# Will this change to a Trainium2 kernel pass its check?

The kernel runs 4 model parts in a row (eva02, gmlpl, whispd, pythia410) on the 8 cores of one Trainium2 chip. It is written with Tile and Bass and kept as a source tree under src/, which a build step joins into one file. The check builds it, runs it in the instruction-level simulator with the race detector on, and compares the outputs with a reference. The source before the change passes.

## The change

~~~diff
--- a/src/common/constants.py
+++ b/src/common/constants.py
@@ -15,21 +15,16 @@
         nc.vector.tensor_copy(self.ident[:], self.ident32[:])
         nc.vector.memset(self.ones[:], 1.0)
         nc.vector.memset(self.power[:], -0.5)
-        self.picks, self.own = {}, {}
-        for a, width, at in ((16, 80, 32), (12, 12, 0), (6, 6, 0)):
+        self.picks = {}
+        for a, width, at in ((16, 80, 32), (12, 12, 0)):
             wide = zone.take(f"pick{a}", [8 * a, width], BF16)
             self.picks[a] = (wide, at)
             if width > a:
                 nc.vector.memset(wide[:], 0.0)
             with nc.allow_low_precision("0 and 1 only"):
                 nc.vector.tensor_reduce(out=wide[:, at:at + a], in_=self.ident[:8 * a, :8 * a].rearrange("p (r j) -> p j r", r=8), axis=AX.X, op=Alu.add)
-        for a in (12, 6):
-            self.own[a] = zone.take(f"own{a}", [8 * a, a], BF16)
         self.half = zone.take("half", [96, 48], BF16)
     def select(self, env):
         nc = env.nc
-        me = env.rank_on(nc.gpsimd)
-        for a, tile in self.own.items():
-            nc.gpsimd.tensor_copy(tile[:], self.ident[:8 * a, bass.ds(me * a, a)])
-        nc.gpsimd.tensor_copy(self.half[:], self.ident[:96, bass.ds(me // 4 * 48, 48)])
+        nc.gpsimd.tensor_copy(self.half[:], self.ident[:96, bass.ds(env.rank_on(nc.gpsimd) // 4 * 48, 48)])
 
--- a/src/pythia410/config.py
+++ b/src/pythia410/config.py
@@ -2,7 +2,6 @@
 D = 1024
 KT = D // 128
 B = 48
-OWN = 6
 HD = 64
 COLS = 128
 PAST = 128
--- a/src/pythia410/output.py
+++ b/src/pythia410/output.py
@@ -1,6 +1,5 @@
 from concourse.mybir import AluOpType as Alu
 from concourse.mybir import ActivationFunctionType as Act
-from src.common.own import sum_rows
 from src.common.section import wait
 from src.pythia410 import config as c
 def up(env, s, p, bank, ready, free=None):
@@ -37,13 +36,21 @@
     s.keep([a, b], p.part, env.arena.pairs[pair])
 def finish(env, s, p, k, pair):
     nc = env.nc
-    ps = env.arena.pair(pair, 512, c.OWN)
-    residual = [(k.ones[:, :c.OWN], p.brow[1]), (k.own[c.OWN][:], p.x)]
-    ticks = sum_rows(env, s, k, ps, p.land, c.OWN, 1, c.OWN, bias=p.brow[0][:], residual=residual)
+    ps, eye = env.arena.pair(pair, 512, c.B), k.ident[:c.B, :c.B]
+    ticks = []
+    for h in range(2):
+        cols = slice(h * 512, (h + 1) * 512)
+        for i in range(2):
+            nc.tensor.matmul(ps[:, h, :], lhsT=k.ones[:, :c.B], rhs=p.brow[i][:, cols], start=i == 0, stop=False)
+        nc.tensor.matmul(ps[:, h, :], lhsT=eye, rhs=p.x[:, cols], start=False, stop=False)
+    for h in range(2):
+        for r in range(8):
+            mm = nc.tensor.matmul(ps[:, h, :], lhsT=eye, rhs=p.parts[:, r, h * 512:(h + 1) * 512], start=False, stop=r == 7)
+        ticks.append(s.pe(mm))
     wait(nc.vector, ticks[0])
-    a = s.dve(nc.vector.tensor_copy(p.yown[:, 0:512], ps[:, 0, :]))
+    a = s.dve(nc.vector.tensor_copy(p.y[:, 0:512], ps[:, 0, :]))
     wait(nc.scalar, ticks[1])
-    b = s.act(nc.scalar.copy(p.yown[:, 512:1024], ps[:, 1, :]))
-    s.keep(ticks[1], p.land, p.x, *p.brow, k.picks[c.OWN][0], k.own[c.OWN], k.ones)
-    s.keep([a, b], p.yown, env.arena.pairs[pair])
+    b = s.act(nc.scalar.copy(p.y[:, 512:1024], ps[:, 1, :]))
+    s.keep(ticks[1], p.parts, p.x, *p.brow, k.ident, k.ones)
+    s.keep([a, b], p.y, env.arena.pairs[pair])
 
--- a/src/pythia410/plan.py
+++ b/src/pythia410/plan.py
@@ -29,6 +29,9 @@
         vec = [(n, s("pythia410_" + n), 128) for n in ("g_a", "b_a", "g_m", "b_m", "b_up")]
         self.cols = Columns(env, zone, "p", 6, vec)
         assert zone.at <= env.whisp_kept
+        zone.rewind(env.whisp_kept)
+        self.parts = t("p_parts", [c.B, 8, c.D])
+        assert zone.at <= env.whisp_outputs
         zone.rewind(env.whisp_outputs)
         self.wup = t("p_wup", [128, c.KT, c.FF])
         self.wdown = t("p_wdown", [128, c.FK, c.D])
@@ -37,11 +40,10 @@
         zone.rewind(env.main_free)
         t = zone.take
         self.part = t("p_part", [c.B, c.D])
-        self.land = t("p_land", [c.B, 1, c.D])
+        self.xn = t("p_xn", [c.B, c.D])
         assert zone.at <= env.whisp_y[0]
         zone.rewind(env.whisp_y[1])
         self.x = t("p_x", [c.B, c.D])
-        self.xn = t("p_xn", [c.B, c.D])
         self.ln = NormBuffers(zone, "p_ln", c.B, c.D, k.power)
         self.rt = t("p_rt", [c.B, 4, 4, c.ROT], F32)
         self.qkv = t("p_qkv", [c.B, 3, c.COLS])
@@ -53,6 +55,5 @@
         self.pn = t("p_pn", [1, 2 * c.B])
         self.new = t("p_new", [128, c.B], F32)
         self.mixt = t("p_mixt", [128, c.B])
-        self.yown = t("p_yown", [c.OWN, c.D])
         self.y = t("p_y", [c.B, c.D])
 
--- a/src/pythia410/project.py
+++ b/src/pythia410/project.py
@@ -4,21 +4,14 @@
 from src.common.section import wait
 from src.common.warm import warm
 from src.pythia410 import config as c
-def enter(env, s, p, k, y, pair, free=None):
+def enter(env, s, p, k, y):
     nc = env.nc
-    ps = env.arena.pair(pair, 512, c.B)
-    pick = k.ident[:96, 48:96]
-    wait(nc.tensor, free)
-    t0 = s.pe(nc.tensor.matmul(ps[:, 0, :], lhsT=pick, rhs=y[:, 0:512], start=True, stop=True))
-    nc.tensor.matmul(ps[:, 1, 0:256], lhsT=pick, rhs=y[:, 512:768], start=True, stop=True)
-    t1 = s.pe(nc.tensor.matmul(ps[:, 1, 256:512], lhsT=pick, rhs=y[:, 0:256], start=True, stop=True))
-    t = row_stats(env, s, p.ln, [(ps[:, h, :], tick) for h, tick in enumerate((t0, t1))], c.EPS)
-    for h in range(2):
-        wait(nc.scalar, p.ln.read[h])
-        copied = s.act(nc.scalar.copy(p.x[:, h * 512:(h + 1) * 512], ps[:, h, :]))
-    done = row_apply(env, s, p.ln, p.xn[:], p.x[:], [t, copied])
-    s.keep(t1, y)
-    s.keep(copied, env.arena.pairs[pair])
+    nc.gpsimd.tensor_copy(p.x[:, 768:1024], y[:, 0:256])
+    again = s.pool(nc.gpsimd.tensor_copy(p.x[:, 512:768], y[:, 512:768]))
+    t = s.dve(nc.vector.tensor_copy(p.x[:, 0:512], y[:, 0:512]))
+    t = row_stats(env, s, p.ln, [(p.x[:, 0:512], t), (p.x[:, 512:1024], again)], c.EPS)
+    done = row_apply(env, s, p.ln, p.xn[:], p.x[:], t)
+    s.keep([s.now("dve"), again], y)
     s.keep(done, p.x)
     return done
 def activations(env, s, p, k, banks, ready, free=None):
--- a/src/pythia410/steps.py
+++ b/src/pythia410/steps.py
@@ -6,7 +6,7 @@
 def tokens(env, k, p, y, idle=0, pieces=1):
     with Section(env, "pythia_in") as s:
         env.fill.idle(s, idle, pieces)
-        u = project.enter(env, s, p, k, y, 0)
+        u = project.enter(env, s, p, k, y)
         warm(env, s, k, 8)
         prime(env, s, k, Act.Gelu_apprx_tanh)
         ha, hm = project.activations(env, s, p, k, (4, 6), u)
--- a/src/schedule.py
+++ b/src/schedule.py
@@ -100,54 +100,52 @@
         m.scatter(eb.part[:], a=16)
     with meet(env, "a", w.pays[:], env.y1[0:2]) as m:
         whisp.cross_attend(env, k, w)
-        m.scatter(w.pay[:], "R (S a) n -> S a R n", a=wc.OWN)
+        m.gather(w.pay[:], STATS)
         gmlp.finish(env, k, g, "a", ea.out, 1)
         m.gather(ga.out[:], TO_DRAM, a=16)
     gmlp.store(env, ga)
     pload.keys(env, q, stream, pcache.CHUNKS, after=w.fm)
-    with meet(env, "a", w.xn[:]) as m:
-        whisp.join(env, k, w)
-        m.gather(w.xn2[:], whisp.TO_ALL)
     with meet(env, "b", gb.rows[:], env.y0[2:5]) as m:
         eva.finish(env, k, e, "b", 1)
         gmlp.norm_rows(env, g, "b", eb.out)
         m.gather(gb.xn[:], SPREAD, a=16)
         m.gather(eb.out[:], TO_DRAM, a=16)
+    pload.values(env, q, stream)
+    pload.rows(env, q, stream)
+    with meet(env, "a", w.parts[:]) as m:
+        whisp.join(env, k, w)
+        m.gather(w.pd[:], STATS)
+    whisp.other_half(env, w)
     pcache.clear(env, q)
-    pload.values(env, q, stream, after=w.cmixt)
-    pload.rows(env, q, stream)
     pload.ffn_weights(env, q, stream)
     pcache.pieces(env, q, k, env.fill, pcache.CHUNKS)
-    with meet(env, "a", w.land[:, 0, :]) as m:
-        whisp.feed_forward(env, k, w)
-        m.scatter(w.pd[:], whisp.TO_OWNERS, a=wc.OWN)
     eva.store(env, eb)
     with meet(env, "b", gb.st_all[:]) as m:
         gmlp.project_in(env, k, g, "b")
         m.gather(gb.st_rows[:], STATS)
-    with meet(env, "a", w.y[:]) as m:
-        whisp.finish(env, k, w)
-        m.gather(w.y2own[:], whisp.TO_ALL)
-    gmlp.project_main(env, k, g, "b")
+    whisp.finish(env, k, w, 1)
     pcache.tables(env, q)
     eva.columns(env, k, q.cols)
     eva.pieces(env, len(env.fill.left))
+    with meet(env, "a", w.parts[:]) as m:
+        m.gather(w.pd0[:], STATS)
+    gmlp.project_main(env, k, g, "b")
     with meet(env, "b", gb.land[:]) as m:
         gmlp.mix(env, k, g, "b")
         gmlp.partials(env, k, g, "b")
         m.scatter(gb.part[:], a=16)
-    with meet(env, "a", q.land[:, 0, :]) as m:
-        pythia.tokens(env, k, q, w.y)
-        m.scatter(q.part[:], whisp.TO_OWNERS, a=pc.OWN)
+    whisp.finish(env, k, w, 0)
+    whisp.store(env, w, 1)
+    whisp.store(env, w, 0)
+    with meet(env, "a", q.parts[:]) as m:
+        pythia.tokens(env, k, q, w.y[1])
+        m.gather(q.part[:], STATS)
     with meet(env, "b", env.y1[2:4]) as m:
         gmlp.finish(env, k, g, "b", eb.out, 1)
         m.gather(gb.out[:], TO_DRAM, a=16)
-    whisp.store(env, w)
-    with meet(env, "a", q.y[:]) as m:
-        pythia.finish(env, k, q)
-        m.gather(q.yown[:], whisp.TO_ALL)
+    pythia.finish(env, k, q)
+    pythia.store(env, q)
     gmlp.store(env, gb)
-    pythia.store(env, q)
 def run(tc, ins, outs):
     env = Env(tc, ins, outs, ZONES)
     nc = env.nc
--- a/src/whispd/cross_attention.py
+++ b/src/whispd/cross_attention.py
@@ -48,7 +48,7 @@
     neg, tot = stats[:, :, :, 0:3], stats[:, :, :, 3:6]
     view = lambda i, n: p.fm[:, i, :n * 12].rearrange("p (i j s) -> p i j s", i=n, j=4)
     low, w, den = view(0, 1), view(1, 2), view(2, 1)
-    both = [c.OWN, 2, 4, 3]
+    both = [c.T, 2, 4, 3]
     def dve(inst):
         t = s.dve(inst)
         wait(nc.vector, t)
@@ -62,7 +62,7 @@
     dve(nc.vector.reciprocal(p.fm[:, 3, :12], p.fm[:, 2, :12]))
     dve(nc.vector.tensor_tensor(out=w, in0=w, in1=view(3, 1).to_broadcast(both), op=Alu.mult))
     for i in range(2):
-        share = p.fm[:, 1, i * 12:(i + 1) * 12].rearrange("p (j h) -> p j h", j=4).unsqueeze(3).to_broadcast([c.OWN, 4, 3, 64])
+        share = p.fm[:, 1, i * 12:(i + 1) * 12].rearrange("p (j h) -> p j h", j=4).unsqueeze(3).to_broadcast([c.T, 4, 3, 64])
         heads = p.pays[:, 4 * i:4 * i + 4, :c.COLS // 2].bitcast(BF16).rearrange("p j (h e) -> p j h e", h=3)
         t = s.dve(nc.vector.tensor_tensor(out=p.cmix[:, i, :].rearrange("p (j h e) -> p j h e", j=4, h=3), in0=heads, in1=share, op=Alu.mult))
     wait(nc.vector, t)
@@ -71,13 +71,13 @@
     return done
 def turn_mix(env, s, p, k, bank, ready, free=None):
     nc = env.nc
-    ps = env.arena.bank16(bank, c.KT * c.OWN).rearrange("p (k t) -> p k t", k=c.KT)
+    ps = env.arena.bank16(bank, c.KT * c.T).rearrange("p (k t) -> p k t", k=c.KT)
     wait(nc.tensor, ready, free)
     for kt in range(c.KT):
-        tr = nc.tensor.transpose(ps[:, kt, :], p.cmix[:, 0, kt * 128:(kt + 1) * 128], k.ident[:c.OWN, :c.OWN])
+        tr = nc.tensor.transpose(ps[:, kt, :], p.cmix[:, 0, kt * 128:(kt + 1) * 128], k.ident[:c.T, :c.T])
     t = s.pe(tr)
     wait(nc.vector, t)
-    u = s.dve(nc.vector.tensor_copy(p.cmixt[:], ps))
+    u = s.dve(nc.vector.tensor_copy(p.mixt[:], ps))
     s.keep(t, p.cmix, k.ident)
     s.keep(u, *env.arena.homes([bank]))
     return u
--- a/src/whispd/ffn.py
+++ b/src/whispd/ffn.py
@@ -15,21 +15,42 @@
     s.keep(t, p.ht, p.wup)
     s.keep(out[-1], p.cols.cols)
     return out
-def down_partial(env, s, p, pair, ready, free=None):
+def down_partial(env, s, p, pair, half, out, ready, free=None):
     nc = env.nc
-    ps = env.arena.pair(pair, 384, c.T)
+    ps = env.arena.pair(pair, 384, c.HALF)
     wait(nc.tensor, free)
     ticks = []
     for h in range(2):
         for m in range(c.FK):
             wait(nc.tensor, ready[m] if h == 0 else None)
-            mm = nc.tensor.matmul(ps[:, h, :], lhsT=p.hid[:, m, :], rhs=p.wdown[:, m, h * 384:(h + 1) * 384], start=m == 0, stop=m == c.FK - 1)
+            mm = nc.tensor.matmul(ps[:, h, :], lhsT=p.hid[:, m, half * c.HALF:(half + 1) * c.HALF], rhs=p.wdown[:, m, h * 384:(h + 1) * 384], start=m == 0, stop=m == c.FK - 1)
         ticks.append(s.pe(mm))
     wait(nc.vector, ticks[0])
-    a = s.dve(nc.vector.tensor_copy(p.pd[:, 0:384], ps[:, 0, :]))
+    a = s.dve(nc.vector.tensor_copy(out[:, 0:384], ps[:, 0, :]))
     wait(nc.scalar, ticks[1])
-    b = s.act(nc.scalar.copy(p.pd[:, 384:768], ps[:, 1, :]))
+    b = s.act(nc.scalar.copy(out[:, 384:768], ps[:, 1, :]))
     s.keep(ticks[-1], p.hid, p.wdown)
-    s.keep([a, b], p.pd, env.arena.pairs[pair])
+    s.keep([a, b], out, env.arena.pairs[pair])
+    return [a, b]
+def finish(env, s, p, k, pair, half, free=None):
+    nc, pick = env.nc, k.ident[:c.T, half * c.HALF:(half + 1) * c.HALF]
+    ps = env.arena.pair(pair, 384, c.HALF)
+    wait(nc.tensor, free)
+    ticks = []
+    for h in range(2):
+        cols = slice(h * 384, (h + 1) * 384)
+        nc.tensor.matmul(ps[:, h, :], lhsT=k.ones[:, :c.HALF], rhs=p.brow[2][:, cols], start=True, stop=False)
+        for part in (p.oh, p.ol):
+            nc.tensor.matmul(ps[:, h, :], lhsT=pick, rhs=part[:, cols], start=False, stop=False)
+    for h in range(2):
+        for r in range(8):
+            mm = nc.tensor.matmul(ps[:, h, :], lhsT=k.ident[:c.HALF, :c.HALF], rhs=p.parts[:, r, h * 384:(h + 1) * 384], start=False, stop=r == 7)
+        ticks.append(s.pe(mm))
+    wait(nc.vector, ticks[0])
+    a = s.dve(nc.vector.tensor_copy(p.y[half][:, 0:384], ps[:, 0, :]))
+    wait(nc.scalar, ticks[1])
+    b = s.act(nc.scalar.copy(p.y[half][:, 384:768], ps[:, 1, :]))
+    s.keep(ticks[-1], p.oh, p.ol, p.brow[2], p.parts, k.ident, k.ones)
+    s.keep([a, b], p.y[half], env.arena.pairs[pair])
     return [a, b]
 
--- a/src/whispd/plan.py
+++ b/src/whispd/plan.py
@@ -12,18 +12,21 @@
         self.wcq = t("w_wcq", [128, c.KT, c.COLS])
         self.wup = t("w_wup", [128, c.KT, c.FF])
         self.wdown = t("w_wdown", [128, c.FK, c.D])
+        self.brow = [None, None, t("w_brow2", [1, c.D])]
+        env.whisp_parts = a["side"].at
         self.ckt = [t(f"w_ckt{g}", [n, c.SRC]) for g, (_, n) in enumerate(c.GROUPS)]
         self.cv = t("w_cv", [128, c.ST, c.COLS])
         self.bv = t("w_bv", [1, 2, c.COLS])
-        self.brow = [t(f"w_brow{i}", [1, c.D]) for i in range(3)]
+        self.brow[:2] = [t(f"w_brow{i}", [1, c.D]) for i in range(2)]
         self.mask = t("w_mask", [c.T, c.T])
-        self.pay = t("w_pay", [c.T, c.PAY], F32)
-        at = a["side"].at
-        self.pd = t("w_pd", [c.T, c.D])
-        self.y2own = t("w_y2own", [c.OWN, c.D])
-        a["side"].rewind(at)
         self.hi = t("w_hi", [c.T, c.D])
         self.lo = t("w_lo", [c.T, c.D])
+        at = a["side"].at
+        a["side"].rewind(env.whisp_parts)
+        self.parts = t("w_parts", [c.HALF, 8, c.D])
+        assert a["side"].at <= at
+        a["side"].rewind(at)
+        self.pay = t("w_pay", [c.T, c.PAY], F32)
         at = env.whisp_outputs = a["side"].at
         self.mem = t("w_mem", [128, c.ST, c.D])
         self.memt = t("w_memt", [128, c.KT, c.SRC])
@@ -46,18 +49,20 @@
         at = zone.at
         self.mix = t("w_mix", [c.HALF, c.COLS])
         zone.rewind(at)
-        self.pays = t("w_pays", [c.OWN, 8, c.PAY], F32)
+        self.pays = t("w_pays", [c.T, 8, c.PAY], F32)
+        zone.rewind(at)
+        self.pd0 = t("w_pd0", [c.HALF, c.D])
         zone.rewind(at)
         self.x0 = t("w_x0", [c.OWN, c.D])
         self.y1 = t("w_y1", [c.OWN, c.D])
-        self.xn2 = t("w_xn2", [c.OWN, c.D])
-        at = zone.at
-        self.y = t("w_y", [c.T, c.D])
-        env.whisp_y = at, zone.at
-        zone.rewind(at)
+        self.pd = t("w_pd", [c.HALF, c.D])
+        start = zone.at
+        self.y = [t(f"w_yh{i}", [c.HALF, c.D]) for i in range(2)]
+        env.whisp_y = start, zone.at
+        zone.rewind(start)
         self.xb = t("w_xb", [c.T, c.D])
         self.xn = t("w_xn", [c.T, c.D])
-        self.ln = [NormBuffers(zone, f"w_ln{i}", n, c.D, k.power) for i, n in enumerate((c.T, c.T, c.OWN))]
+        self.ln = [NormBuffers(zone, f"w_ln{i}", n, c.D, k.power) for i, n in enumerate((c.T, c.T, c.T))]
         self.ht = t("w_ht", [128, c.KT, c.T])
         self.q = [t(f"w_q{g}", [n, c.T]) for g, (_, n) in enumerate(c.GROUPS)]
         self.kt = [t(f"w_kt{g}", [n, c.T]) for g, (_, n) in enumerate(c.GROUPS)]
@@ -67,10 +72,9 @@
         self.p = t("w_p", [c.HALF, c.HEADS, c.T])
         self.pt = t("w_pt", [c.T, c.HEADS, c.HALF])
         self.mixt = t("w_mixt", [128, c.KT, c.T])
-        self.cmixt = t("w_cmixt", [128, c.KT, c.OWN])
-        self.oh = t("w_oh", [c.OWN, c.D])
-        self.ol = t("w_ol", [c.OWN, c.D])
-        self.fm = t("w_fm", [c.OWN, 4, 24], F32)
+        self.oh = t("w_oh", [c.T, c.D])
+        self.ol = t("w_ol", [c.T, c.D])
+        self.fm = t("w_fm", [c.T, 4, 24], F32)
         zone = env.arena["wave_a"]
         t, start = zone.take, env.block_diagonal
         zone.rewind(start)
@@ -78,7 +82,7 @@
         zone.rewind(start)
         self.cp = [t(f"w_cp{h}", [c.T, c.SRC]) for h in range(2)]
         zone.rewind(start)
-        self.cmix = t("w_cmix", [c.OWN, 2, c.D])
+        self.cmix = t("w_cmix", [c.T, 2, c.D])
         self.cpt = [t(f"w_cpt{h}", [128, c.ST, c.T]) for h in range(2)]
         zone.rewind(start)
 
--- a/src/whispd/steps.py
+++ b/src/whispd/steps.py
@@ -1,8 +1,7 @@
 from concourse.mybir import ActivationFunctionType as Act
 from src.common.norm import row_norm
-from src.common.own import sum_rows
-from src.common.section import Section, wait
-from src.common.warm import prime, warm
+from src.common.section import Section
+from src.common.warm import prime
 from src.whispd import config as c
 from src.whispd import cross_attention, enter, ffn, self_attention
 from src.whispd.block import back, heads_t, norm_sum, turn
@@ -45,39 +44,25 @@
         env.fill.idle(s, idle, pieces)
         prime(env, s, k, Act.Exp)
         t = cross_attention.join(env, s, p)
+        u = cross_attention.turn_mix(env, s, p, k, 4, t)
+        ps, eye = a.pair(0, 384, c.T), k.ident[:c.T, :c.T]
+        ticks = back(env, s, k, ps, c.T, p.mixt, p.wco, p.brow[1], [(eye, p.hi), (eye, p.lo)], u)
+        s.keep(ticks[-1], p.mixt, p.wco, p.brow[1], p.hi, p.lo, k.ident, k.ones)
+        t, low = norm_sum(env, s, p.ln[2], ps, ticks, p.oh, p.ol, p.xn)
         env.fill.idle(s, 6)
-        u = cross_attention.turn_mix(env, s, p, k, 4, t)
-        ps = a.pair(0, 384, c.OWN)
-        mine = k.own[c.OWN][:]
-        ticks = back(env, s, k, ps, c.OWN, p.cmixt, p.wco, p.brow[1], [(mine, p.hi), (mine, p.lo)], u)
-        s.keep(ticks[-1], p.cmixt, p.wco, p.brow[1], p.hi, p.lo, k.own[c.OWN], k.ones)
-        t, low = norm_sum(env, s, p.ln[2], ps, ticks, p.oh, p.ol, p.xn2)
-        env.fill.idle(s, 6)
-        s.keep(t, p.xn2)
         s.keep(low, a.pairs[0])
-def feed_forward(env, k, p, idle=0, pieces=1):
-    with Section(env, "whisp_ffn") as s:
-        env.fill.idle(s, idle, pieces)
-        ready = turn(env, s, p, k, p.xn, p.ht, (4, 6), "g_m", "b_m", None)
+        ready = turn(env, s, p, k, p.xn, p.ht, (4, 6), "g_m", "b_m", t)
         s.keep(s.now("pe"), p.xn)
         prime(env, s, k, Act.Gelu_apprx_tanh)
-        hid = ffn.up(env, s, p, (0, 1, 2), ready)
-        warm(env, s, k, 2)
-        ffn.down_partial(env, s, p, 2, hid, ready)
-        s.keep(hid, env.arena.pairs[0], env.arena.pairs[1])
-def finish(env, k, p, idle=0, pieces=1):
-    nc, a = env.nc, env.arena
+        hid = ffn.up(env, s, p, (2, 3, 0), [ready, low])
+        ffn.down_partial(env, s, p, 2, 1, p.pd, hid, ready)
+        s.keep(hid, a.pairs[0], a.pairs[1], p.hid)
+def other_half(env, p):
+    with Section(env, "whisp_half") as s:
+        ffn.down_partial(env, s, p, 2, 0, p.pd0, [None] * c.FK)
+def finish(env, k, p, half):
     with Section(env, "whisp_out") as s:
-        env.fill.idle(s, idle, pieces)
-        ps = a.pair(0, 384, c.OWN)
-        eye = k.ident[:c.OWN, :c.OWN]
-        ticks = sum_rows(env, s, k, ps, p.land, c.OWN, 1, c.OWN, bias=p.brow[2][:], residual=[(eye, p.oh), (eye, p.ol)])
-        s.keep(ticks[-1], p.land, p.oh, p.ol, p.brow[2], k.picks[c.OWN][0], k.ident, k.ones)
-        wait(nc.vector, ticks[0])
-        x = s.dve(nc.vector.tensor_copy(p.y2own[:, 0:384], ps[:, 0, :]))
-        wait(nc.scalar, ticks[1])
-        y = s.act(nc.scalar.copy(p.y2own[:, 384:768], ps[:, 1, :]))
-        s.keep([x, y], p.y2own, a.pairs[0])
-def store(env, p):
-    env.nc.sync.dma_start(out=env.outs[2][:, :], in_=p.y[:])
+        ffn.finish(env, s, p, k, 1, half)
+def store(env, p, half):
+    env.nc.sync.dma_start(out=env.outs[2][half * c.HALF:(half + 1) * c.HALF, :], in_=p.y[half][:])
 
~~~

## Review

The diff replaces several scatters with gathers that use the STATS pattern; w.pay, w.pd, w.pd0 and q.part are sent through them, and w.pays, w.parts and q.parts receive. Which schedule lines use meet, gather, scatter, STATS and TO_OWNERS before the change?

~~~text
$ grep -rnE 'def (meet|gather|scatter|keep|norm_sum|back|now|row_norm|row_stats|row_apply)\b|STATS|TO_ALL|TO_OWNERS|whisp_(kept|outputs|y|parts)|main_free|with meet|zone\.rewind' src
src/gmlpl/plan.py:4:from src.common.norm import NormBuffers, STATS
src/gmlpl/plan.py:43:        self.vst = t(f"g_vst_{w}", [128, n, STATS], F32)
src/gmlpl/plan.py:44:        self.st_rows = t(f"g_str_{w}", [n * STATS, 128], F32)
src/gmlpl/plan.py:45:        self.st_all = t(f"g_sta_{w}", [n * STATS, 8, 128], F32)
src/schedule.py:5:from src.common.exchange import SPREAD, STATS, meet
src/schedule.py:44:    with meet(env, "a", ea.land[:]) as m:
src/schedule.py:48:    with meet(env, "a", ea.rows[:]) as m:
src/schedule.py:52:    with meet(env, "b", eb.land[:]) as m:
src/schedule.py:55:    with meet(env, "a", ea.st_all[:]) as m:
src/schedule.py:57:        m.gather(ea.st_rows[:], STATS)
src/schedule.py:59:    with meet(env, "b", eb.rows[:]) as m:
src/schedule.py:62:    with meet(env, "a", ea.land[:]) as m:
src/schedule.py:67:    with meet(env, "a", ga.rows[:], env.y0[0:2]) as m:
src/schedule.py:74:    with meet(env, "a", ga.st_all[:]) as m:
src/schedule.py:76:        m.gather(ga.st_rows[:], STATS)
src/schedule.py:81:    with meet(env, "b", eb.st_all[:]) as m:
src/schedule.py:83:        m.gather(eb.st_rows[:], STATS)
src/schedule.py:84:    with meet(env, "a", w.land[:, 0, :], ga.land[:]) as m:
src/schedule.py:86:        m.scatter(g.part3[:], whisp.TO_OWNERS, a=wc.OWN)
src/schedule.py:89:    with meet(env, "a", w.xb[:]) as m:
src/schedule.py:91:        m.gather(w.y1[:], whisp.TO_ALL)
src/schedule.py:94:    with meet(env, "a", w.mg[:]) as m:
src/schedule.py:96:        m.gather(w.mix[:], STATS)
src/schedule.py:98:    with meet(env, "b", eb.land[:]) as m:
src/schedule.py:101:    with meet(env, "a", w.pays[:], env.y1[0:2]) as m:
src/schedule.py:108:    with meet(env, "a", w.xn[:]) as m:
src/schedule.py:110:        m.gather(w.xn2[:], whisp.TO_ALL)
src/schedule.py:111:    with meet(env, "b", gb.rows[:], env.y0[2:5]) as m:
src/schedule.py:121:    with meet(env, "a", w.land[:, 0, :]) as m:
src/schedule.py:123:        m.scatter(w.pd[:], whisp.TO_OWNERS, a=wc.OWN)
src/schedule.py:125:    with meet(env, "b", gb.st_all[:]) as m:
src/schedule.py:127:        m.gather(gb.st_rows[:], STATS)
src/schedule.py:128:    with meet(env, "a", w.y[:]) as m:
src/schedule.py:130:        m.gather(w.y2own[:], whisp.TO_ALL)
src/schedule.py:135:    with meet(env, "b", gb.land[:]) as m:
src/schedule.py:139:    with meet(env, "a", q.land[:, 0, :]) as m:
src/schedule.py:141:        m.scatter(q.part[:], whisp.TO_OWNERS, a=pc.OWN)
src/schedule.py:142:    with meet(env, "b", env.y1[2:4]) as m:
src/schedule.py:146:    with meet(env, "a", q.y[:]) as m:
src/schedule.py:148:        m.gather(q.yown[:], whisp.TO_ALL)
(84 lines in all)
~~~

The grep put the imports of STATS and meet at src/schedule.py:5, from src.common.exchange; the printed lines show no definition. How does src/common/exchange.py collect, order and read back the transfers, and what shape does STATS expect of a sender of 48 rows?

~~~text
$ cat -n src/common/exchange.py | sed -n '1,80p'
1	from contextlib import contextmanager
2	from src.common.env import GROUPS
3	SCATTER = "R (S a) b n -> S (R a) b n"
4	SPREAD = "R (b a) n -> S (R a) b n"
5	STATS = "R p f -> S p R f"
6	class Meeting:
7	    def __init__(self, cc, dsts):
8	        self.cc, self.left = cc, list(zip(dsts, cc.sems))
9	    def send(self, src, **word):
10	        dst, sem = self.left.pop(0)
11	        inc = self.cc.remote_dma_broadcast_einops(dst, src, remote_sem=sem, **word)
12	        self.cc.wait_inc(sem, inc, acquire=[dst])
13	    def gather(self, src, pattern, **sizes):
14	        self.send(src, repeat=pattern, sizes=sizes or None)
15	    def scatter(self, src, pattern=SCATTER, **sizes):
16	        self.send(src, rearrange=pattern, sizes=sizes)
17	@contextmanager
18	def meet(env, stream, *dsts):
19	    with env.tc.collective(replica_groups=GROUPS, shared_outs=list(dsts), sems=len(dsts), stream=stream) as cc:
20	        yield Meeting(cc, dsts)
~~~

exchange.py lines 5 to 20: STATS lands eight senders as p, R, f, and the collective is given its destinations ahead of the body of the with. The diff opens meet on w.parts around whisp.join, which reads p.hi, p.lo and p.brow[1] from the zone w.parts overlays. Which tiles, sizes and rewinds stand in src/whispd/plan.py before the change?

~~~text
$ cat -n src/whispd/plan.py | sed -n '1,80p'
1	from src.common.arena import BF16, F32
2	from src.common.columns import Columns
3	from src.common.norm import NormBuffers
4	from src.whispd import config as c
5	class Plan:
6	    def __init__(self, env, k):
7	        a, s = env.arena, env.src
8	        t = a["side"].take
9	        self.wckv = t("w_wckv", [128, c.KT, 2, c.COLS])
10	        self.wqkv = t("w_wqkv", [128, c.KT, 3, c.COLS])
11	        env.whisp_kept = a["side"].at
12	        self.wcq = t("w_wcq", [128, c.KT, c.COLS])
13	        self.wup = t("w_wup", [128, c.KT, c.FF])
14	        self.wdown = t("w_wdown", [128, c.FK, c.D])
15	        self.ckt = [t(f"w_ckt{g}", [n, c.SRC]) for g, (_, n) in enumerate(c.GROUPS)]
16	        self.cv = t("w_cv", [128, c.ST, c.COLS])
17	        self.bv = t("w_bv", [1, 2, c.COLS])
18	        self.brow = [t(f"w_brow{i}", [1, c.D]) for i in range(3)]
19	        self.mask = t("w_mask", [c.T, c.T])
20	        self.pay = t("w_pay", [c.T, c.PAY], F32)
21	        at = a["side"].at
22	        self.pd = t("w_pd", [c.T, c.D])
23	        self.y2own = t("w_y2own", [c.OWN, c.D])
24	        a["side"].rewind(at)
25	        self.hi = t("w_hi", [c.T, c.D])
26	        self.lo = t("w_lo", [c.T, c.D])
27	        at = env.whisp_outputs = a["side"].at
28	        self.mem = t("w_mem", [128, c.ST, c.D])
29	        self.memt = t("w_memt", [128, c.KT, c.SRC])
30	        end = a["side"].at
31	        a["side"].rewind(at)
32	        self.wo = t("w_wo", [128, c.KT, c.D])
33	        self.wco = t("w_wco", [128, c.KT, c.D])
34	        assert a["side"].at == end
35	        self.hid = t("w_hid", [128, c.FK, c.T])
36	        self.land = t("w_land", [c.T, 1, c.D])
37	        vec = [(n, s("whispd_" + n), 128) for n in ("g_a", "b_a", "g_c", "b_c", "g_m", "b_m", "b_up")]
38	        for n in ("b_q", "b_k", "b_cq", "b_ck"):
39	            vec += [(f"{n}{g}", env.ins["whispd_" + n][x:x + m], m) for g, (x, m) in enumerate(c.GROUPS)]
40	        self.cols = Columns(env, a["side"], "w", 6, vec)
41	        self.tokens(env, k)
42	    def tokens(self, env, k):
43	        zone = env.arena["main"]
44	        zone.rewind(env.main_free)
45	        t = zone.take
46	        at = zone.at
47	        self.mix = t("w_mix", [c.HALF, c.COLS])
48	        zone.rewind(at)
49	        self.pays = t("w_pays", [c.OWN, 8, c.PAY], F32)
50	        zone.rewind(at)
51	        self.x0 = t("w_x0", [c.OWN, c.D])
52	        self.y1 = t("w_y1", [c.OWN, c.D])
53	        self.xn2 = t("w_xn2", [c.OWN, c.D])
54	        at = zone.at
55	        self.y = t("w_y", [c.T, c.D])
56	        env.whisp_y = at, zone.at
57	        zone.rewind(at)
58	        self.xb = t("w_xb", [c.T, c.D])
59	        self.xn = t("w_xn", [c.T, c.D])
60	        self.ln = [NormBuffers(zone, f"w_ln{i}", n, c.D, k.power) for i, n in enumerate((c.T, c.T, c.OWN))]
61	        self.ht = t("w_ht", [128, c.KT, c.T])
62	        self.q = [t(f"w_q{g}", [n, c.T]) for g, (_, n) in enumerate(c.GROUPS)]
63	        self.kt = [t(f"w_kt{g}", [n, c.T]) for g, (_, n) in enumerate(c.GROUPS)]
64	        self.v = t("w_v", [c.T, c.COLS])
65	        self.neg = t("w_neg", [c.T, c.HEADS], F32)
66	        self.sum = t("w_sum", [c.T, c.HEADS], F32)
67	        self.p = t("w_p", [c.HALF, c.HEADS, c.T])
68	        self.pt = t("w_pt", [c.T, c.HEADS, c.HALF])
69	        self.mixt = t("w_mixt", [128, c.KT, c.T])
70	        self.cmixt = t("w_cmixt", [128, c.KT, c.OWN])
71	        self.oh = t("w_oh", [c.OWN, c.D])
72	        self.ol = t("w_ol", [c.OWN, c.D])
73	        self.fm = t("w_fm", [c.OWN, 4, 24], F32)
74	        zone = env.arena["wave_a"]
75	        t, start = zone.take, env.block_diagonal
76	        zone.rewind(start)
77	        self.mg = t("w_mg", [c.HALF, 8, c.COLS])
78	        zone.rewind(start)
79	        self.cp = [t(f"w_cp{h}", [c.T, c.SRC]) for h in range(2)]
80	        zone.rewind(start)
~~~

The plan in the diff sizes w_parts, w_ckt, w_cv, w_bv, w_mask, w_hi and w_lo through constants of src/whispd/config.py and gives w.pays c.T rows. What values do these constants have there?

~~~text
$ grep -rnE '^[A-Z_, ]+ ?=' src/whispd
src/whispd/config.py:3:D = 768
src/whispd/config.py:4:KT = D // 128
src/whispd/config.py:5:T = 96
src/whispd/config.py:6:HALF = 48
src/whispd/config.py:7:OWN = 12
src/whispd/config.py:8:HEADS = 3
src/whispd/config.py:9:HD = 64
src/whispd/config.py:10:COLS = HEADS * HD
src/whispd/config.py:11:GROUPS = ((0, 128), (128, 64))
src/whispd/config.py:12:SRC = 768
src/whispd/config.py:13:ST = SRC // 128
src/whispd/config.py:14:FF = 384
src/whispd/config.py:15:FK = FF // 128
src/whispd/config.py:16:PAY = COLS // 2 + 6
src/whispd/config.py:17:EPS = 1e-5
src/whispd/config.py:18:MASK = -1e30
src/whispd/config.py:19:ON_ACT = (4, 5)
src/whispd/config.py:20:SHARDS = {"whispd_w_up": (None, ALL8), "whispd_b_up": (ALL8,), "whispd_w_down": (ALL8, None), "whispd_mem": ("core_a", None)}
src/whispd/steps.py:9:TO_OWNERS = "R (S a) n -> S (R a) n"
src/whispd/steps.py:10:TO_ALL = "R a n -> S (R a) n"
~~~

In the plan in the diff, with T = 96, D = SRC = 768: from whisp_parts ckt takes 3072, cv 2304, bv 768, two brows 3072, mask 192, so w_hi starts at 9408 and w_lo at 10944, while w_parts spans 8*768*2 = 12288 bytes. It overlays brow1, hi and lo. Where does the library define collective and its claim of shared_outs?

~~~text
$ grep -rnE 'shared_outs|def collective|def remote_dma_broadcast_einops|def wait_inc' lib/concourse
(library or docs, not printed)
~~~

The grep listed a shared_outs field at lib/concourse/tile.py 692 and a method collective_wait_slots at lib/concourse/tile_rust.pyi 695; it did not show when a slot is claimed. As w_parts overlays w_hi, w_lo and brow1, whose reads lie in the body, do the stub lines state that the claim waits at entry for the releases of the old occupants?

~~~text
$ cat -n lib/concourse/tile_rust.pyi | sed -n '655,734p'
(library or docs, not printed)
~~~

The stub lines state slot functions for semaphores and not when destinations are claimed. The same grep put a function named collective at lib/concourse/kernels/custom_comms/integration.py 7088 and the shared_outs field at lib/concourse/tile.py 692. What do lines 640 to 719 of tile.py say of the signal that tells peers a destination is free, and of its place against the body?

~~~text
$ cat -n lib/concourse/tile.py | sed -n '640,719p'
(library or docs, not printed)
~~~

tile.py lines 687 to 695 name the last semaphore of an entry barrier, the barrier's signals, and a wait for that semaphore, which the transfer verbs add, once in a basic block; when those signals may fire against body reads is still open. The diff reads p.hi, p.lo and brow1 in whisp.join through back of src/whispd/block.py, and norm_sum follows it. What do those functions wait on and keep?

~~~text
$ cat -n src/whispd/block.py | sed -n '1,75p'
1	from concourse.mybir import AluOpType as Alu
2	from concourse.mybir import ActivationFunctionType as Act
3	from src.common.norm import row_apply, row_stats
4	from src.common.section import wait
5	from src.whispd import config as c
6	def halves(t):
7	    return t.rearrange("p (h n) -> p h n", h=2)
8	def turn(env, s, p, k, src, dst, banks, gain, bias, ready, free=None):
9	    nc, rows = env.nc, src.shape[0]
10	    wait(nc.tensor, ready, free)
11	    out = []
12	    for kts, bank, on_act in ((tuple(kt for kt in range(c.KT) if kt not in c.ON_ACT), banks[0], False), (c.ON_ACT, banks[1], True)):
13	        ps = env.arena.bank16(bank, len(kts) * rows).rearrange("p (k r) -> p k r", r=rows)
14	        for i, kt in enumerate(kts):
15	            tr = nc.tensor.transpose(ps[:, i, :], src[:, kt * 128:(kt + 1) * 128], k.ident[:rows, :rows])
16	        t = s.pe(tr)
17	        wait(nc.scalar if on_act else nc.vector, t)
18	        for i, kt in enumerate(kts):
19	            if on_act:
20	                u = s.act(nc.scalar.activation(out=dst[:, kt, :], in_=ps[:, i, :], func=Act.Identity, scale=p.cols(gain, kt), bias=p.cols(bias, kt)))
21	            else:
22	                u = s.dve(nc.vector.tensor_scalar(out=dst[:, kt, :], in0=ps[:, i, :], scalar1=p.cols(gain, kt), scalar2=p.cols(bias, kt), op0=Alu.mult, op1=Alu.add))
23	            out.append(u)
24	        s.keep(u, *env.arena.homes([bank]), p.cols.cols)
25	    s.keep(t, k.ident)
26	    return out
27	def norm_sum(env, s, buf, ps, ticks, hi, lo, xn):
28	    nc = env.nc
29	    t = row_stats(env, s, buf, [(ps[:, h, :], ticks[h]) for h in range(2)], c.EPS)
30	    wait(nc.scalar, buf.read)
31	    high = s.act(nc.scalar.copy(halves(hi[:]), ps))
32	    done = row_apply(env, s, buf, halves(xn[:]), ps, [t, high])
33	    low = s.dve(nc.vector.tensor_tensor(out=halves(lo[:]), in0=ps, in1=halves(hi[:]), op=Alu.subtract))
34	    s.keep(low, hi, lo)
35	    return done, low
36	def heads_t(env, s, p, dst, w, ht, banks, name, scale=1.0, cols=None, ready=None, free=None):
37	    nc, n = env.nc, ht.shape[2]
38	    out = []
39	    wait(nc.tensor, free, ready)
40	    for g, (x, m) in enumerate(c.GROUPS):
41	        ps = env.arena.bank(banks[g], n, m)
42	        for kt in range(c.KT):
43	            mm = nc.tensor.matmul(ps, lhsT=w[:, kt, x:x + m], rhs=ht[:, kt, :], start=kt == 0, stop=kt == c.KT - 1)
44	        wait(nc.vector, s.pe(mm))
45	        src = ps if cols is None else ps[:, cols]
46	        t = s.dve(nc.vector.tensor_scalar(out=dst[g][:, :src.shape[-1]], in0=src, scalar1=p.cols(f"{name}{g}"), scalar2=scale, op0=Alu.add, op1=Alu.mult))
47	        s.keep(t, *env.arena.homes([banks[g]]))
48	        out.append(t)
49	    return out
50	def back(env, s, k, ps, rows, at, w, row, residuals, ready, free=None):
51	    nc = env.nc
52	    wait(nc.tensor, free)
53	    ticks = []
54	    for h in range(2):
55	        cols = slice(h * 384, (h + 1) * 384)
56	        nc.tensor.matmul(ps[:, h, :], lhsT=k.ones[:, :rows], rhs=row[:, cols], start=True, stop=False)
57	        for lhs, rhs in residuals:
58	            nc.tensor.matmul(ps[:, h, :], lhsT=lhs, rhs=rhs[:, cols], start=False, stop=False)
59	    wait(nc.tensor, ready)
60	    for h in range(2):
61	        cols = slice(h * 384, (h + 1) * 384)
62	        for kt in range(c.KT):
63	            mm = nc.tensor.matmul(ps[:, h, :], lhsT=at[:, kt, :], rhs=w[:, kt, cols], start=False, stop=kt == c.KT - 1)
64	        ticks.append(s.pe(mm))
65	    return ticks
~~~

block.py lines 50 to 58: back reads row, hi and lo as moving operands on nc.tensor; norm_sum (block.py 27 to 35) keeps its own arguments hi and lo, which are p.oh and p.ol in join. Any order between these reads and w_parts comes from outside back. In src/common/section.py, imported in the diff, how do sections declare reads to Tile, and what do keep, now and wait on nested lists do?

~~~text
$ cat -n src/common/section.py | sed -n '1,80p'
1	from collections import namedtuple
2	Tick = namedtuple("Tick", "line n")
3	class Line:
4	    def __init__(self, tc, name, step=1):
5	        self.sem, self.step, self.n = tc.alloc_semaphore(name), step, 0
6	    def mark(self, inst):
7	        inst.then_inc(self.sem, self.step)
8	        self.n += self.step
9	        return Tick(self, self.n)
10	    @property
11	    def now(self):
12	        return Tick(self, self.n)
13	def flat(ticks):
14	    for t in ticks:
15	        if isinstance(t, (list, tuple)) and not isinstance(t, Tick):
16	            yield from flat(t)
17	        elif t is not None:
18	            yield t
19	def wait(engine, *ticks):
20	    top = {}
21	    for t in flat(ticks):
22	        if t.n > top.get(t.line, 0):
23	            top[t.line] = t.n
24	    for line, n in top.items():
25	        engine.wait_ge(line.sem, n)
26	class Section:
27	    def __init__(self, env, name):
28	        self.env, self.name, self.done = env, name, {}
29	        self.lines, self.kept, self.bank7 = env.lines, {}, None
30	    def __enter__(self):
31	        for line in self.lines.values():
32	            line.n = 0
33	        self.guard = self.env.tc.tile_critical(name=self.name, done=self.done)
34	        self.guard.__enter__()
35	        return self
36	    def __exit__(self, *error):
37	        if error[0] is None:
38	            for (_, line), (tensor, n) in self.kept.items():
39	                self.done.setdefault((line.sem, n), []).append(tensor[:])
40	            for line in self.lines.values():
41	                if line.n:
42	                    self.done.setdefault((line.sem, line.n), [])
43	        return self.guard.__exit__(*error)
44	    def pe(self, inst):
45	        return self.lines["pe"].mark(inst)
46	    def act(self, inst):
47	        return self.lines["act"].mark(inst)
48	    def dve(self, inst):
49	        return self.lines["dve"].mark(inst)
50	    def pool(self, inst):
51	        return self.lines["pool"].mark(inst)
52	    def now(self, name):
53	        return self.lines[name].now
54	    def keep(self, ticks, *tensors):
55	        for tick in flat([ticks]):
56	            for tensor in tensors:
57	                key = tensor.name, tick.line
58	                if tick.n > self.kept.get(key, (None, 0))[1]:
59	                    self.kept[key] = tensor, tick.n
~~~

section.py lines 26 to 42: each section is one tile_critical whose done map lists the kept tensors under semaphore values. Whether w_parts counts as a successor of w_hi and w_lo or as the same bytes is not shown there. In src/common/arena.py, imported at plan.py line 1, how does take register a tile that lies over others, and how does it bound a rewound zone?

~~~text
$ cat -n src/common/arena.py | sed -n '1,80p'
1	from concourse import mybir
2	BF16, F32, U8 = mybir.dt.bfloat16, mybir.dt.float32, mybir.dt.uint8
3	WIDTH = {BF16: 2, F32: 4, U8: 1}
4	BASE = 16512
5	TOP = 229312
6	HOME = (0, 0, 1, 1, 2, 2, 3, 4)
7	class Zone:
8	    def __init__(self, nc, name, start, end):
9	        self.nc, self.name, self.start, self.end, self.at, self.high = nc, name, start, end, start, start
10	    def take(self, name, shape, dtype=BF16):
11	        size = WIDTH[dtype]
12	        for n in shape[1:]:
13	            size *= n
14	        size = (size + 31) // 32 * 32
15	        assert self.at + size <= self.end, f"zone {self.name}: {name} needs {size} bytes, {self.end - self.at} left"
16	        tensor = self.nc.alloc_sbuf_tensor_at(name, list(shape), dtype, offset=self.at)
17	        self.at += size
18	        self.high = max(self.high, self.at)
19	        return tensor
20	    def rewind(self, to=None):
21	        self.at = self.start if to is None else to
22	class Arena:
23	    def __init__(self, nc, zones):
24	        self.nc = nc
25	        assert nc.sbuf_base <= BASE
26	        self.slab = nc.alloc_sbuf_tensor("arena", [128, TOP - nc.sbuf_base], U8)
27	        at, self.zones = BASE, {}
28	        for name, size in zones:
29	            self.zones[name] = Zone(nc, name, at, at + size)
30	            at += size
31	        assert at <= TOP, f"zones reach {at - TOP} bytes past the end"
32	        self.pairs = [nc.alloc_psum_tensor(f"banks{i}", [128, 1 + (i < 3), 512], F32) for i in range(5)]
33	    def __getitem__(self, name):
34	        return self.zones[name]
35	    def span(self, name, first, last):
36	        self.zones[name] = Zone(self.nc, name, self.zones[first].start, self.zones[last].end)
37	        return self.zones[name]
38	    def homes(self, banks):
39	        return [self.pairs[i] for i in sorted({HOME[b] for b in banks})]
40	    def bank(self, i, n=512, rows=128):
41	        return self.pairs[HOME[i]][:rows, i % 2 if i < 6 else 0, :n]
42	    def bank16(self, i, n=1024, rows=128):
43	        return self.pairs[HOME[i]][:].bitcast(BF16)[:rows, i % 2 if i < 6 else 0, :n]
44	    def pair(self, i, n=512, rows=128):
45	        return self.pairs[i][:rows, :, :n]
~~~

arena.py lines 10 to 19: take calls alloc_sbuf_tensor_at at a fixed offset, so w_parts and w_hi, w_lo, w_brow1 share bytes without a tile slot. The deciding matter is the entry barrier of meet. What do the pages in docs/ say of shared_outs, of when the signals of that barrier fire, and of reads of the destination's bytes in the body?

~~~text
$ grep -rnE 'shared_outs|entry barrier|tc\.collective|alloc_sbuf_tensor_at' docs
(library or docs, not printed)
~~~

The grep pointed to docs/trainium-docs/programming-models/02-tile.md 87 and 154: for a critical section with done=, outside its body and at its edges, tensors that alloc_sbuf_tensor_at put on shared bytes under different names (a handle that the kernel builds itself aside) are ordered as if their accesses overlapped in one tensor; and, in a list on pools that lie on the bytes of released pools, a signal that lets other cores write a tile has to name that tile, in its release=, in the synchronizes= that remote_sem_update also takes, or in shared_outs. Open is whether that signal waits for body reads. Do lines 561 to 639 of lib/concourse/tile.py say which accesses the entry barrier follows?

~~~text
$ cat -n lib/concourse/tile.py | sed -n '561,639p'
(library or docs, not printed)
~~~

The docstring at lines 604 to 639 of tile.py has lines that describe a ready signal on the Pool queue that waits by slots and arrivals; they do not state that it waits for body reads. With join inside meet, reads of w_brow1, w_hi and w_lo follow that signal in program order. Does the check report a data race on these bytes?

## Verdict

1. The diff replaces owner sums with gathers of eight partials into w.parts and q.parts and opens meet(w.parts) before whisp.join.
2. Placement (plan.py 15-27, config.py, arena.py 10-19): from whisp_parts, ckt 3072, cv 2304, bv 768 give 6144; two brows 3072, 9216; mask 192, 9408; hi 9408-10944; lo 10944-12480. w.parts spans 48 rows and 8*768*2 = 12288 bytes, so it shares bytes with brow1 (7680-9216), hi and lo. The assert 12288 <= 12480 passes; it keeps w.parts off w_pay, not off brow1, hi and lo.
3. Before, the meet around join received into w.xn, and hi and lo had separate bytes from it and from w.land.
4. Now exchange.py 18-20 enters the collective with w.parts before the body. back (block.py 54-58) then reads brow1, hi and lo on nc.tensor. The meet stands ahead of join in program order, so the ready signal likely waits for earlier accesses, not for these later reads.
5. A faster core that has received the ready signals can finish its join and send w.pd into w.parts while a slower core still reads. The wait_inc comes after the send (exchange.py 11-12) and cannot order them. This weighs most: data race.
6. q.parts, 16384 bytes from whisp_kept, also covers brow2 and the first 3328 bytes of w.parts, but its meet opens after both whisp.finish calls; pythia.tokens in the diff does not read those bytes.
7. Still open: pload.values without after, and the nested ready list in ffn.up; neither was read.

Forecast: data race.

## The check

~~~text
tile_stack_eva02_gmlpl_whispd_pythia410.py: 48 modules, 2359 lines
E   concourse.bass_interp.WorkerRaceCondition: Worker process crashed during simulation: 1 (exit code 1), 2 (exit code 1), 3 (exit code 1), 4 (exit code 1), 5 (exit code 1), 6 (exit code 1), 7 (exit code 1)
E   Worker 1 raised bass_rust.RaceCondition: Multi-core race on timed_kernel/w_parts_266: prior op issued by core 0, current op issued by core 7 (detected on core 0)
E   WRITE(timed_kernel/w_parts_266) without proper synchronization with prior op READ(timed_kernel/w_lo_265) which is core 0 PE instruction #960, but this WRITE is only synchronized with core 0 PE instructions through #947.
E   Prior Instruction I-2768 :  PE Matmult out=[dt.float32@banks0_set:[[1024, 96], [1, 384]]] in=[dt.bfloat16@timed_kernel/w_lo_265_set:[[768, 96], [1, 384]], dt.bfloat16@timed_kernel/ident_96_set:[[128, 96], [1, 96]]] start_tensor_calc=False stop_tensor_calc=False tile_size=(128, 128) tile_position=(0, 0)  layer=timed_kernel
E   Current Instruction I-2880 :  PL RemoteDMABroadcastHostgenTriggerAnt wait:S[monotonic_255]>=R[Pool_monotonic_255_cnt] out=[dt.bfloat16@timed_kernel/w_parts_266_set:[[6144, 48], [1, 6144]]] in=[dt.bfloat16@timed_kernel/w_pd_281_set:[[768, 48], [1, 768]]] contiguous_bytes=1536 remote_sem=120 remote_sem_name=collective_3_88 local_sem_update=SyncUpdate(sync_type='semaphore', id=130, ant_name='DMAHOSTGEN3_88', update_mode='sem-add-imm', update_value=16, update_reg=None) src_stride_d=0 src_stride_i=262144 src_stride_j=0 dst_stride_s=1536 dst_stride_i=262144 dst_stride_j=0 dim_i=48 dim_j=1 dst_shared=False cce=0 cce_dtype=0 replica_group_size=8 port_peer_only=False  layer=timed_kernel
E   Prior READ AP: PhysicalAccessPattern(ap=[[768, 96], [1, 384]], offset=0, dtype=dt.bfloat16, dynamic_ap_info=None, memref='timed_kernel/w_lo_265', memsetref='timed_kernel/w_lo_265_set', shape_register=None, bass_ap=None)
E   Current WRITE AP: PhysicalAccessPattern(ap=[[6144, 48], [1, 768]], offset=5376, dtype=dt.bfloat16, dynamic_ap_info=None, memref='timed_kernel/w_parts_266', memsetref='timed_kernel/w_parts_266_set', shape_register=None, bass_ap=None)
E   Shadow view of prior READ:1620
E   Shadow view of current WRITE:1756
E   Prior Instruction Traceback:
E     File "test_sim_stack_eva02_gmlpl_whispd_pythia410.py", line 1161, in test_tile_stack_eva02_gmlpl_whispd_pythia410
E       _rtest()
E     File "test_sim_stack_eva02_gmlpl_whispd_pythia410.py", line 867, in test_tile_stack_eva02_gmlpl_whispd_pythia410
E       _ret = tile_stack_eva02_gmlpl_whispd_pythia410_kernel(tc, ins, outs)
E     File "src/main.py:9, in tile_stack_eva02_gmlpl_whispd_pythia410_kernel
E       schedule__run(tc, ins, outs)
E     File "src/schedule.py:161, in schedule__run
E       schedule__program(env, k, stream, e, g, w, q)
E     File "src/schedule.py:116, in schedule__program
E       whispd_steps__join(env, k, w)
E     File "src/whispd/steps.py:49, in whispd_steps__join
E       ticks = whispd_block__back(env, s, k, ps, whispd_config__T, p.mixt, p.wco, p.brow[1], [(eye, p.hi), (eye, p.lo)], u)
E     File "src/whispd/block.py:58, in whispd_block__back
E       nc.tensor.matmul(ps[:, h, :], lhsT=lhs, rhs=rhs[:, cols], start=False, stop=False)
E   Current Instruction Traceback:
E     File "test_sim_stack_eva02_gmlpl_whispd_pythia410.py", line 1161, in test_tile_stack_eva02_gmlpl_whispd_pythia410
E       _rtest()
E     File "test_sim_stack_eva02_gmlpl_whispd_pythia410.py", line 867, in test_tile_stack_eva02_gmlpl_whispd_pythia410
E       _ret = tile_stack_eva02_gmlpl_whispd_pythia410_kernel(tc, ins, outs)
E     File "src/main.py:9, in tile_stack_eva02_gmlpl_whispd_pythia410_kernel
E       schedule__run(tc, ins, outs)
E     File "src/schedule.py:161, in schedule__run
E       schedule__program(env, k, stream, e, g, w, q)
E     File "src/schedule.py:117, in schedule__program
E       m.gather(w.pd[:], common_exchange__STATS)
E     File "src/common/exchange.py:14, in gather
E       self.send(src, repeat=pattern, sizes=sizes or None)
E     File "src/common/exchange.py:11, in send
E       inc = self.cc.remote_dma_broadcast_einops(dst, src, remote_sem=sem, **word)
E     File "concourse/tile.py", line 989, in remote_dma_broadcast_einops
E     File "concourse/bass.py", line 830, in remote_dma_broadcast_einops
E   (The other workers' errors are in this exception's `raised`, and on stderr.)
1 failed
~~~

## Finding the cause

The check answered yes: RaceCondition, core 7 writes w_parts while the PE read of w_lo by core 0 at block.py 58 is unordered. The trace also passes schedule.py 116 and 117, so a cure may be to end the reads before the collective opens. How do lines 95 to 152 of the changed src/schedule.py order join, the meets and the loads around it?

~~~text
$ cat -n src/schedule.py | sed -n '95,152p'
95	        whisp.self_attend(env, k, w)
96	        m.gather(w.mix[:], STATS)
97	    pload.attention_weights(env, q, stream, after=w.mixt)
98	    with meet(env, "b", eb.land[:]) as m:
99	        eva.down(env, k, e, "b")
100	        m.scatter(eb.part[:], a=16)
101	    with meet(env, "a", w.pays[:], env.y1[0:2]) as m:
102	        whisp.cross_attend(env, k, w)
103	        m.gather(w.pay[:], STATS)
104	        gmlp.finish(env, k, g, "a", ea.out, 1)
105	        m.gather(ga.out[:], TO_DRAM, a=16)
106	    gmlp.store(env, ga)
107	    pload.keys(env, q, stream, pcache.CHUNKS, after=w.fm)
108	    with meet(env, "b", gb.rows[:], env.y0[2:5]) as m:
109	        eva.finish(env, k, e, "b", 1)
110	        gmlp.norm_rows(env, g, "b", eb.out)
111	        m.gather(gb.xn[:], SPREAD, a=16)
112	        m.gather(eb.out[:], TO_DRAM, a=16)
113	    pload.values(env, q, stream)
114	    pload.rows(env, q, stream)
115	    with meet(env, "a", w.parts[:]) as m:
116	        whisp.join(env, k, w)
117	        m.gather(w.pd[:], STATS)
118	    whisp.other_half(env, w)
119	    pcache.clear(env, q)
120	    pload.ffn_weights(env, q, stream)
121	    pcache.pieces(env, q, k, env.fill, pcache.CHUNKS)
122	    eva.store(env, eb)
123	    with meet(env, "b", gb.st_all[:]) as m:
124	        gmlp.project_in(env, k, g, "b")
125	        m.gather(gb.st_rows[:], STATS)
126	    whisp.finish(env, k, w, 1)
127	    pcache.tables(env, q)
128	    eva.columns(env, k, q.cols)
129	    eva.pieces(env, len(env.fill.left))
130	    with meet(env, "a", w.parts[:]) as m:
131	        m.gather(w.pd0[:], STATS)
132	    gmlp.project_main(env, k, g, "b")
133	    with meet(env, "b", gb.land[:]) as m:
134	        gmlp.mix(env, k, g, "b")
135	        gmlp.partials(env, k, g, "b")
136	        m.scatter(gb.part[:], a=16)
137	    whisp.finish(env, k, w, 0)
138	    whisp.store(env, w, 1)
139	    whisp.store(env, w, 0)
140	    with meet(env, "a", q.parts[:]) as m:
141	        pythia.tokens(env, k, q, w.y[1])
142	        m.gather(q.part[:], STATS)
143	    with meet(env, "b", env.y1[2:4]) as m:
144	        gmlp.finish(env, k, g, "b", eb.out, 1)
145	        m.gather(gb.out[:], TO_DRAM, a=16)
146	    pythia.finish(env, k, q)
147	    pythia.store(env, q)
148	    gmlp.store(env, gb)
149	def run(tc, ins, outs):
150	    env = Env(tc, ins, outs, ZONES)
151	    nc = env.nc
152	    env.y0 = nc.dram_tensor("y0_all", [ec.SLOTS, 128, ec.D], dt.bfloat16)
~~~

The schedule lines show where join sits, and the message names w_parts and w_lo, which the plan takes from the side zone. Do lines 8 to 60 of the changed src/whispd/plan.py confirm that w_brow1, w_hi and w_lo lie under w_parts, and is there room to lie elsewhere?

~~~text
$ cat -n src/whispd/plan.py | sed -n '8,60p'
8	        t = a["side"].take
9	        self.wckv = t("w_wckv", [128, c.KT, 2, c.COLS])
10	        self.wqkv = t("w_wqkv", [128, c.KT, 3, c.COLS])
11	        env.whisp_kept = a["side"].at
12	        self.wcq = t("w_wcq", [128, c.KT, c.COLS])
13	        self.wup = t("w_wup", [128, c.KT, c.FF])
14	        self.wdown = t("w_wdown", [128, c.FK, c.D])
15	        self.brow = [None, None, t("w_brow2", [1, c.D])]
16	        env.whisp_parts = a["side"].at
17	        self.ckt = [t(f"w_ckt{g}", [n, c.SRC]) for g, (_, n) in enumerate(c.GROUPS)]
18	        self.cv = t("w_cv", [128, c.ST, c.COLS])
19	        self.bv = t("w_bv", [1, 2, c.COLS])
20	        self.brow[:2] = [t(f"w_brow{i}", [1, c.D]) for i in range(2)]
21	        self.mask = t("w_mask", [c.T, c.T])
22	        self.hi = t("w_hi", [c.T, c.D])
23	        self.lo = t("w_lo", [c.T, c.D])
24	        at = a["side"].at
25	        a["side"].rewind(env.whisp_parts)
26	        self.parts = t("w_parts", [c.HALF, 8, c.D])
27	        assert a["side"].at <= at
28	        a["side"].rewind(at)
29	        self.pay = t("w_pay", [c.T, c.PAY], F32)
30	        at = env.whisp_outputs = a["side"].at
31	        self.mem = t("w_mem", [128, c.ST, c.D])
32	        self.memt = t("w_memt", [128, c.KT, c.SRC])
33	        end = a["side"].at
34	        a["side"].rewind(at)
35	        self.wo = t("w_wo", [128, c.KT, c.D])
36	        self.wco = t("w_wco", [128, c.KT, c.D])
37	        assert a["side"].at == end
38	        self.hid = t("w_hid", [128, c.FK, c.T])
39	        self.land = t("w_land", [c.T, 1, c.D])
40	        vec = [(n, s("whispd_" + n), 128) for n in ("g_a", "b_a", "g_c", "b_c", "g_m", "b_m", "b_up")]
41	        for n in ("b_q", "b_k", "b_cq", "b_ck"):
42	            vec += [(f"{n}{g}", env.ins["whispd_" + n][x:x + m], m) for g, (x, m) in enumerate(c.GROUPS)]
43	        self.cols = Columns(env, a["side"], "w", 6, vec)
44	        self.tokens(env, k)
45	    def tokens(self, env, k):
46	        zone = env.arena["main"]
47	        zone.rewind(env.main_free)
48	        t = zone.take
49	        at = zone.at
50	        self.mix = t("w_mix", [c.HALF, c.COLS])
51	        zone.rewind(at)
52	        self.pays = t("w_pays", [c.T, 8, c.PAY], F32)
53	        zone.rewind(at)
54	        self.pd0 = t("w_pd0", [c.HALF, c.D])
55	        zone.rewind(at)
56	        self.x0 = t("w_x0", [c.OWN, c.D])
57	        self.y1 = t("w_y1", [c.OWN, c.D])
58	        self.pd = t("w_pd", [c.HALF, c.D])
59	        start = zone.at
60	        self.y = [t(f"w_yh{i}", [c.HALF, c.D]) for i in range(2)]
~~~

The message names a read, of w_lo, that back issues inside whisp.join. If join moves ahead of the collective, the ready signal likely follows the ticks that join keeps for those tensors. Which ticks does join in the changed src/whispd/steps.py keep for p.brow, p.hi and p.lo?

~~~text
$ cat -n src/whispd/steps.py | sed -n '12,70p'
12	        env.fill.idle(s, idle, pieces)
13	        enter.own_rows(env, s, p, k, bias, pair)
14	def self_attend(env, k, p, idle=0, pieces=1):
15	    with Section(env, "whisp_self") as s:
16	        env.fill.idle(s, idle, pieces)
17	        env.fill.idle(s, 7)
18	        t = row_norm(env, s, [p.ln[0]], [(p.xb[:], p.xn[:], None)], c.EPS)
19	        s.keep(t, p.xb)
20	        ready = turn(env, s, p, k, p.xn, p.ht, (4, 6), "g_a", "b_a", t)
21	        s.keep(ready, p.xn)
22	        prime(env, s, k, Act.Exp)
23	        got = self_attention.project(env, s, p, k, ready)
24	        self_attention.attend(env, s, p, k, *got)
25	def cross_attend(env, k, p, idle=0, pieces=1):
26	    a = env.arena
27	    with Section(env, "whisp_cross") as s:
28	        env.fill.idle(s, idle, pieces)
29	        u = self_attention.turn_mix(env, s, p, k, 5)
30	        ps = a.pair(0, 384, c.T)
31	        ticks = back(env, s, k, ps, c.T, p.mixt, p.wo, p.brow[0], [(k.ident[:c.T, :c.T], p.xb)], u)
32	        s.keep(ticks[-1], p.mixt, p.wo, p.brow[0], p.xb, k.ones)
33	        t, low = norm_sum(env, s, p.ln[1], ps, ticks, p.hi, p.lo, p.xn)
34	        env.fill.idle(s, 6)
35	        ready = turn(env, s, p, k, p.xn, p.ht, (4, 6), "g_c", "b_c", t)
36	        s.keep(ready, p.xn)
37	        prime(env, s, k, Act.Exp)
38	        qs = heads_t(env, s, p, p.q, p.wcq, p.ht, (2, 3), "b_cq", 0.125, ready=ready)
39	        s.keep(s.now("pe"), p.wcq, p.ht)
40	        cross_attention.attend(env, s, p, k, [qs, low])
41	def join(env, k, p, idle=0, pieces=1):
42	    a = env.arena
43	    with Section(env, "whisp_join") as s:
44	        env.fill.idle(s, idle, pieces)
45	        prime(env, s, k, Act.Exp)
46	        t = cross_attention.join(env, s, p)
47	        u = cross_attention.turn_mix(env, s, p, k, 4, t)
48	        ps, eye = a.pair(0, 384, c.T), k.ident[:c.T, :c.T]
49	        ticks = back(env, s, k, ps, c.T, p.mixt, p.wco, p.brow[1], [(eye, p.hi), (eye, p.lo)], u)
50	        s.keep(ticks[-1], p.mixt, p.wco, p.brow[1], p.hi, p.lo, k.ident, k.ones)
51	        t, low = norm_sum(env, s, p.ln[2], ps, ticks, p.oh, p.ol, p.xn)
52	        env.fill.idle(s, 6)
53	        s.keep(low, a.pairs[0])
54	        ready = turn(env, s, p, k, p.xn, p.ht, (4, 6), "g_m", "b_m", t)
55	        s.keep(s.now("pe"), p.xn)
56	        prime(env, s, k, Act.Gelu_apprx_tanh)
57	        hid = ffn.up(env, s, p, (2, 3, 0), [ready, low])
58	        ffn.down_partial(env, s, p, 2, 1, p.pd, hid, ready)
59	        s.keep(hid, a.pairs[0], a.pairs[1], p.hid)
60	def other_half(env, p):
61	    with Section(env, "whisp_half") as s:
62	        ffn.down_partial(env, s, p, 2, 0, p.pd0, [None] * c.FK)
63	def finish(env, k, p, half):
64	    with Section(env, "whisp_out") as s:
65	        ffn.finish(env, s, p, k, 1, half)
66	def store(env, p, half):
67	    env.nc.sync.dma_start(out=env.outs[2][half * c.HALF:(half + 1) * c.HALF, :], in_=p.y[half][:])
~~~

The results answer: plan.py 16 to 27 put w_brow1, w_hi and w_lo under w_parts, and the plan lines show no clear gap of 12288 bytes; steps.py 50 keeps the last tick of back for p.hi, p.lo and p.brow[1]. schedule.py 115 opens the collective ahead of join. Does the kernel pass once join precedes the collective?

RaceCondition: the send at schedule.py 117, issued by core 7, writes w_parts of core 0 without order after the PE read of w_lo by core 0 at block.py 58. plan.py 16 to 27 place w_parts over w_brow1, w_hi and w_lo. schedule.py 115 opens the collective on w_parts before whisp.join at 116, so the ready signal comes earlier in program order than the reads in join and does not wait for them. Another core that finishes its own join may send while core 0 still reads. The layout in plan.py together with join inside the meet set this off. With join ahead of the meet, the ready signal likely follows the tick that steps.py 50 keeps for p.brow[1], p.hi and p.lo, and the send then follows that signal.

~~~diff
--- a/src/schedule.py
+++ b/src/schedule.py
@@ -112,8 +112,8 @@
         m.gather(eb.out[:], TO_DRAM, a=16)
     pload.values(env, q, stream)
     pload.rows(env, q, stream)
+    whisp.join(env, k, w)
     with meet(env, "a", w.parts[:]) as m:
-        whisp.join(env, k, w)
         m.gather(w.pd[:], STATS)
     whisp.other_half(env, w)
     pcache.clear(env, q)
~~~

The race between the send into w_parts and the read of w_lo should vanish, and the check likely passes. The residual risk is another fault that this first error hid, for example in the load that lost its after argument.

~~~text
tile_stack_eva02_gmlpl_whispd_pythia410.py: 48 modules, 2359 lines
Relative error of output 0 in the simulator: 5.331e-03
Relative error of output 1 in the simulator: 6.437e-03
Relative error of output 2 in the simulator: 7.844e-03
Relative error of output 3 in the simulator: 8.276e-03
1 passed
~~~

The fix was run again with one part left out at a time (lines of the changed kernel):
- src/schedule.py:115: needed; without it: E   concourse.bass_interp.WorkerFailure: Worker process crashed during simulation: 3 (exit code 1), 6 (exit code 1)
- src/schedule.py:116: needed; without it: E   concourse.bass_interp.WorkerFailure: Worker process crashed during simulation: 1 (exit code 1), 3 (exit code 1), 4 (exit code 1), 5 (exit code 1), 6 (exit code 1), 7 (exit code 1), 8 (exit code 1)

## Why

In the changed src/whispd/plan.py, lines 16 to 27 put w_parts over the bytes of w_brow1, w_hi and w_lo. src/schedule.py opened the meet on w_parts at line 115, before whisp.join at 116, whose back reads those three tensors at block.py 56 and 58. In the failing run the send of w_pd by core 7 wrote w_parts on core 0, ordered after that core's PE instructions only through #947, while the read of w_lo was #960. With whisp.join moved ahead of that meet and plan.py unchanged, the check passed. The message names w_lo; the runs do not isolate w_hi or w_brow1.

To carry away: join's read of w_lo raced inside a meet whose destination shared its bytes, and held inside a meet on w_xn, which lies in another zone, and ahead of the meet on w_parts.

Read before the verdict: src/common/exchange.py:1-80, src/whispd/plan.py:1-80, lib/concourse/tile_rust.pyi:655-734, lib/concourse/tile.py:640-719, src/whispd/block.py:1-75, src/common/section.py:1-80, src/common/arena.py:1-80, lib/concourse/tile.py:561-639.
